# Will this change to a Trainium2 kernel pass its check?

The kernel runs 4 model parts in a row (aimv2, gmlpb, mamba370, rnnt) on the 8 cores of one Trainium2 chip. It is written with Tile and Bass and kept as a source tree under src/, which a build step joins into one file. The check builds it, runs it in the instruction-level simulator with the race detector on, and compares the outputs with a reference. The source before the change passes.

## The change

~~~diff
--- a/src/aimv2/mlp.py
+++ b/src/aimv2/mlp.py
@@ -1,11 +1,14 @@
 from concourse import bass
 from src.aimv2.config import DK, HT, LOADS
 from src.common.env import ACT, ALU
-from src.common.tables import EXP_TANH, LOG_EXP, use
+from src.common.tables import EXP_TANH, LOG_EXP, WITH_TANH, use
 N = 96
 COLS = 128 * HT
+C_UNITS = (0, 2, 0, 1, 1, 3, 0, 1, 1, 2, 0)
 def silu_times(env, out, tmp, gate, up):
     nc = env.nc
+    if env.act_table not in WITH_TANH:
+        use(env, EXP_TANH)
     nc.scalar.activation(out=tmp, in_=gate, func=ACT.Tanh, scale=0.5)
     nc.vector.scalar_tensor_tensor(out=tmp, in0=tmp, scalar=1.0, in1=gate, op0=ALU.add, op1=ALU.mult)
     nc.vector.scalar_tensor_tensor(out=out, in0=tmp, scalar=0.5, in1=up, op0=ALU.mult, op1=ALU.mult)
@@ -33,12 +36,13 @@
             for j in range(2):
                 for k in range(DK):
                     nc.tensor.matmul(ps[:, j], w[:, j, k, 128 * i : 128 * i + 128], h2[:, :, k, :], start=k == 0, stop=k == DK - 1)
-            env.background("c", 0 if m == 0 else 2 if m + 1 == HT else 1)
+            env.background("c", C_UNITS[m])
             silu_times(env, self.hid[:, m], env.tile("act_ab")[:], ps[:, 0], ps[:, 1])
         use(env, LOG_EXP)
         steps = self.project(0, (2, 3))
-        for _ in range(3):
+        for _ in range(5):
             next(steps)
+        env.background("c", 3)
         env.background("rest", 2)
         next(steps)
         return self.y0T
@@ -48,9 +52,8 @@
         for m in range(HT):
             for d in range(4):
                 nc.tensor.matmul(accs[d // 2][:, d % 2], self.down[half][:, m, 128 * d : 128 * d + 128], self.hid[:, m], start=m == 0 and d % 2 == 0, stop=m == HT - 1 and d % 2 == 1)
-            if m == HT // 2:
+            if m % 3 == 2 or m == HT - 1:
                 yield
-        yield
         mine, theirs, got = env.tile(f"part_own{half}"), env.tile(f"part_peer{half}"), env.exchange.tiles[f"part_got{half}"]
         for j, acc in enumerate(accs):
             cut = slice(2 * j, 2 * j + 2)
--- a/src/aimv2/mlp_tp.py
+++ b/src/aimv2/mlp_tp.py
@@ -9,13 +9,14 @@
 class MlpTp:
     def __init__(self, env):
         self.env = env
-    def load(self):
-        env, ins = self.env, self.env.ins
-        self.w, self.w_dn = env.tile("w_guC"), env.tile("w_dnC")
-        cols = bass.ds(env.pid * TP, TP)
+    def load_up(self):
+        env, ins, cols = self.env, self.env.ins, bass.ds(self.env.pid * TP, TP)
+        self.w = env.tile("w_guC")
         env.stream.weights(self.w, *((self.w[:, j], ins[f"aimv2_w_{key}"][:, cols].rearrange("(k p) h -> p k h", p=128)) for j, key in enumerate(("gate", "up"))))
+    def load_down(self):
+        env, self.w_dn = self.env, self.env.tile("w_dnC")
         for m, (h0, n) in enumerate(TP_TILES):
-            env.stream.load(self.w_dn[:n, m, :], ins["aimv2_w_down"][bass.ds(env.pid * TP + h0, n), :])
+            env.stream.load(self.w_dn[:n, m, :], env.ins["aimv2_w_down"][bass.ds(env.pid * TP + h0, n), :])
     def run(self, x2, h2):
         env, nc = self.env, self.env.nc
         (back,), all_h2 = env.boxes, env.exchange.tiles["h2_c_all"]
@@ -23,7 +24,7 @@
         yield
         hid = env.tile("hid_c")
         for m, (h0, n) in enumerate(TP_TILES):
-            ps = [env.bank(b, [128, CORES, C]) for b in (4, 5)]
+            ps = [env.bank(b, [128, CORES, C]) for b in ((4, 5) if m else (6, 7))]
             for j in range(2):
                 for k in range(DK):
                     nc.tensor.matmul(ps[j][:n], self.w[:, j, k, h0 : h0 + n], all_h2[:, :, k, :], start=k == 0, stop=k == DK - 1)
--- a/src/aimv2/oproj.py
+++ b/src/aimv2/oproj.py
@@ -1,6 +1,6 @@
 from src.aimv2.config import D, DK, HEADS, PARTS
 from src.common.env import ACT, ALU
-from src.common.norms import rsqrt
+from src.common.norms import rsqrt, rsqrt_slow
 HALF = DK // 2
 def products(env, part, w_o, got, banks):
     n = PARTS[part][0]
@@ -15,17 +15,20 @@
     nc, n = env.nc, PARTS[part][0]
     x2, xg, sq, rs = (env.tile(f"{k}_{part}") for k in ("x2", "xg", "sq", "rs"))
     h2 = env.exchange.tiles["h2_ab"] if part == "ab" else env.tile("h2_c")
-    total, cuts = env.bank(bank, [128, n]), [slice(HALF * j, HALF * j + HALF) for j in range(2)]
+    cuts = [slice(HALF * j, HALF * j + HALF) for j in range(2)]
     for cut, ps in zip(cuts, products):
         nc.vector.tensor_tensor(out=x2[:, cut], in0=ps[:], in1=xT[:, cut], op=ALU.add)
         nc.scalar.activation(out=sq[:, cut], in_=x2[:, cut], func=ACT.Square)
         for d in range(cut.start, cut.stop):
             nc.vector.tensor_scalar(out=xg[:, d, :], in0=x2[:, d, :], scalar1=vec.col("g_m", d), scalar2=None, op0=ALU.mult)
+    yield
+    total = env.bank(bank, [128, n])
     for d in range(DK):
         nc.tensor.matmul(total[:], env.consts.ones[:], sq[:, d, :], start=d == 0, stop=d == DK - 1)
-    rsqrt(env, rs[:], total[:], 1.0 / D)
+    (rsqrt if part == "ab" else rsqrt_slow)(env, rs[:], total[:], 1.0 / D)
+    yield
     own = h2[:, 0] if part == "ab" else h2[:]
     for cut in cuts:
         last = nc.vector.tensor_tensor(out=own[:, cut], in0=xg[:, cut], in1=rs[:].unsqueeze(1).to_broadcast([128, HALF, n]), op=ALU.mult)
-    return x2, h2, last
+    yield x2, h2, last
 
--- a/src/aimv2/plan.py
+++ b/src/aimv2/plan.py
@@ -23,11 +23,11 @@
         "w_dn1": Buf([128, HT, 512], BF16, "a_mlp", "a_down"),
         "hid_ab": Buf([128, HT, 2, 96], BF16, "a_mlp", "a_down"),
         "act_ab": Buf([128, 2, 96], F32, "a_mlp", "a_mlp2", 3),
-        "w_guC": Buf([128, 2, DK, 352], BF16, "g_in", "r_mlp"),
+        "w_guC": Buf([128, 2, DK, 352], BF16, "a_down", "r_mlp"),
         "w_dnC": Buf([128, 3, 1024], BF16, "g_in", "end"),
         "h2_c_all": Buf([128, 8, DK, 64], BF16, "start", "r_mlp"),
-        "act_c": Buf([128, 512], F32, "g_spat", "end", 2),
-        "hid_c": Buf([128, 3, 512], BF16, "g_spat", "end"),
+        "act_c": Buf([128, 512], F32, "g_in", "end", 2),
+        "hid_c": Buf([128, 3, 512], BF16, "g_in", "end"),
         "part_c": Buf([128, 8, DK, 64], BF16, "m_mix", "end"),
         "sums_c": Buf([128, 8, DK, 64], BF16, "m_out", "end"),
     }
--- a/src/aimv2/stages.py
+++ b/src/aimv2/stages.py
@@ -43,7 +43,7 @@
         self.vec.turn(4)
     def cross(self):
         env = self.env
-        self.x2, self.h2, sent = normed(env, "ab", products(env, "ab", self.w_o, self.got, (0, 1)), self.xT["ab"], self.vec, 2)
+        *_, (self.x2, self.h2, sent) = normed(env, "ab", products(env, "ab", self.w_o, self.got, (0, 1)), self.xT["ab"], self.vec, 2)
         env.exchange.swap(self.h2[:, 1], self.h2[:, 0])
         env.stream.hold(sent)
         self.mlp.load_down(1)
@@ -68,9 +68,10 @@
         for half in products(env, "c", self.w_o, got, (6, 7)):
             ps.append(half)
             yield
-        x2, h2, _ = normed(env, "c", ps, self.xT["c"], self.vec, 4)
-        yield
-        yield from self.tp.run(x2, h2)
+        for step in normed(env, "c", ps, self.xT["c"], self.vec, 6):
+            if step is None:
+                yield
+        yield from self.tp.run(*step[:2])
         for half in range(2):
             send(env, "c", rows(env, "c", self.tp.y0T, half, 5), half)
             yield
--- a/src/common/consts.py
+++ b/src/common/consts.py
@@ -8,7 +8,7 @@
     "pick": Buf([128, 4, 128], BF16, "start", LAST),
     "mean": Buf([128, 128], BF16, "start", LAST),
     "tri": Buf([128, 512], BF16, "start", LAST),
-    "causal": Buf([128, 128], F32, "start", LAST),
+    "after": Buf([128, 128], BF16, "start", LAST),
     "half": Buf([128, 2], F32, "start", LAST),
     "eps": Buf([128, 1], F32, "start", LAST),
 }
@@ -20,7 +20,7 @@
         nc.vector.memset(self.eps[:], 1e-05)
         self.half = env.tile("half")
         nc.vector.memset(self.half[:], -0.5)
-        self.ident, self.ones, self.tri, self.causal = (env.tile(n) for n in ("ident", "ones", "tri", "causal"))
+        self.ident, self.ones, self.tri, self.after = (env.tile(n) for n in ("ident", "ones", "tri", "after"))
         nc.gpsimd.memset(one[:], 1.0)
         nc.gpsimd.affine_select(out=self.ident[:], in_=one[:, :128], pattern=[[-1, 128]], compare_op=ALU.is_equal, fill=0.0, base=0, channel_multiplier=1)
         nc.gpsimd.affine_select(out=self.tri[:], in_=one[:], pattern=[[1, 512]], compare_op=ALU.is_ge, fill=0.0, base=0, channel_multiplier=-1)
@@ -29,6 +29,5 @@
         nc.gpsimd.tensor_scalar(out=self.mean[:], in0=one[:, :128], scalar1=1.0 / 512, scalar2=None, op0=ALU.mult)
         self.pick = env.tile("pick")
         nc.gpsimd.affine_select(out=self.pick[:], in_=one[:].rearrange("p (j m) -> p j m", j=4), pattern=[[-32, 4], [0, 128]], compare_op=ALU.is_equal, fill=0.0, base=0, channel_multiplier=1)
-        nc.gpsimd.memset(self.causal[:], 0.0)
-        nc.gpsimd.affine_select(out=self.causal[:], in_=self.causal[:], pattern=[[1, 128]], compare_op=ALU.is_ge, fill=-1e30, base=0, channel_multiplier=-1)
+        nc.gpsimd.affine_select(out=self.after[:], in_=one[:, :128], pattern=[[-1, 128]], compare_op=ALU.is_gt, fill=0.0, base=0, channel_multiplier=1)
 
--- a/src/common/norms.py
+++ b/src/common/norms.py
@@ -8,6 +8,9 @@
     n = in_.shape[0]
     env.nc.vector.tensor_scalar(out=out, in0=in_, scalar1=scale, scalar2=1e-05, op0=ALU.mult, op1=ALU.add)
     env.nc.gpsimd.tensor_tensor(out=out, in0=out, in1=env.consts.half[:n, : out.shape[1]], op=ALU.pow)
+def rsqrt_slow(env, out, in_, scale):
+    env.nc.vector.tensor_scalar(out=out, in0=in_, scalar1=scale, scalar2=1e-05, op0=ALU.mult, op1=ALU.add)
+    env.nc.gpsimd.tensor_tensor(out=out, in0=out, in1=env.consts.half[:, :1].to_broadcast(list(out.shape)), op=ALU.pow)
 def rms_scale(env, ps, sq, rs, x, nk, size):
     nc = env.nc
     nc.scalar.activation(out=sq, in_=x, func=ACT.Square)
--- a/src/common/tables.py
+++ b/src/common/tables.py
@@ -1,5 +1,6 @@
 LOG_EXP, EXP_TANH = "natural_log_exp_and_others", "exp_and_others"
 GELU, SILU, SIGMOID = "gelu_apprx_tanh_and_others", "silu_and_others", "sigmoid_and_others"
+WITH_TANH = (EXP_TANH, GELU, SILU, SIGMOID)
 def use(env, name):
     if getattr(env, "act_table", None) != name:
         env.act_table = name
--- a/src/gmlpb/spatial.py
+++ b/src/gmlpb/spatial.py
@@ -9,6 +9,6 @@
         add_row(env, ps[:].rearrange("p c n -> p (c n)"), prm.short, cut, 0, start=True, stop=False)
         for r in range(CORES):
             nc.tensor.matmul(ps[:], side[:, r, P * h : P * h + P], prm.w_posT[:, r, cut], start=False, stop=r == CORES - 1)
-        nc.scalar.copy(out=mixed[:, :, h, at : at + n], in_=ps[:])
-    return mixed
+        sent = nc.scalar.copy(out=mixed[:, :, h, at : at + n], in_=ps[:])
+    return mixed, sent
 
--- a/src/gmlpb/stages.py
+++ b/src/gmlpb/stages.py
@@ -14,7 +14,8 @@
         env, nc, vec = self.env, self.env.nc, self.prm.vec
         h, tmp = env.tile("g_h"), [env.tile(f"g_ln_{n}") for n in ("c", "sq", "rs")]
         for step, _ in enumerate(layer_norm(env, env.banks([0, 1]), h[:], env.y0T[:, :DK, :], tmp, DK, D)):
-            env.background("c", step)
+            env.background("rest", 1)
+            env.background("c", 1 - step)
         for k in range(DK):
             g, b = vec.col("g_a", k), vec.col("b_a", k)
             if k % 2:
@@ -22,6 +23,7 @@
             else:
                 nc.vector.tensor_scalar(out=h[:, k, :], in0=h[:, k, :], scalar1=g, scalar2=b, op0=ALU.mult, op1=ALU.add)
         use(env, GELU)
+        env.background("c", 2)
         self.h = h
     def project(self, first_rows):
         env = self.env
@@ -33,14 +35,15 @@
         env.background("rest", 1)
         gate_half(env, self.prm, self.h, self.u, 0, CT // 2, (2, 3))
         first_rows()
-        env.background("c", 2)
+        env.background("c", 3)
     def spatial(self):
         env = self.env
-        mixed = spatial(env, self.prm, self.side)
+        mixed, sent = spatial(env, self.prm, self.side)
         env.exchange.broadcast(self.got[:].rearrange("p (r h) n -> p r h n", r=CORES), mixed[:], rearrange="R p S h n -> S p R h n")
-        env.background("c", 1)
+        env.stream.hold(sent)
         gate_half(env, self.prm, self.h, self.u, CT // 2, CT, (0, 1, 2))
         env.background("rest", 1)
+        env.background("c", 3)
     def finish(self):
         self.env.y1 = out_proj(self.env, self.prm, self.u, self.got)
     def emit(self):
--- a/src/mamba370/decay.py
+++ b/src/mamba370/decay.py
@@ -12,9 +12,18 @@
             for a in range(b + 1):
                 nc.tensor.matmul(ps[:, b, :], tri[:, 128 * (b - a) : 128 * (b - a) + 128], self.da[:, a, :], start=a == 0, stop=a == b)
         nc.vector.tensor_scalar(out=self.minus_run[:], in0=ps[:], scalar1=-1.0, scalar2=None, op0=ALU.mult)
-    def along(self, h, bank):
-        nc, ps = self.env.nc, self.env.bank(bank, [128, T])
+    def later(self):
+        env, shape = self.env, [128, TILES, 128]
+        self.after = env.tile("m_after")
+        for h in range(MYH):
+            env.nc.vector.tensor_tensor(out=self.after[:, h], in0=env.consts.after[:].unsqueeze(1).to_broadcast(shape), in1=self.da[:, :, h : h + 1].to_broadcast(shape), op=ALU.mult)
+    def exponents(self, h, banks):
+        nc, tri, rest = self.env.nc, self.env.consts.tri, T - 128
+        near, far = (self.env.bank(b, [128, n]) for b, n in zip(banks, (T, rest)))
         for a in range(TILES):
-            nc.tensor.matmul(ps[:, 128 * a :], self.da[:, a, h : h + 1].to_broadcast([128, 128]), self.env.consts.tri[:, : T - 128 * a], start=a == 0, stop=a == TILES - 1)
-        return ps
+            nc.tensor.matmul(near[:, 128 * a : 128 * a + 128], self.after[:, h, a, :], tri[:, :128], start=True, stop=True)
+        for a in range(TILES):
+            at, n = (0, rest) if a == 0 else (128 * (a - 1), T - 128 * a)
+            nc.tensor.matmul(far[:, at:], self.da[:, a, h : h + 1].to_broadcast([128, 128]), tri[:, T - n :] if a == 0 else tri[:, :n], start=a == 0, stop=a == TILES - 1)
+        return near, far
 
--- a/src/mamba370/mix.py
+++ b/src/mamba370/mix.py
@@ -8,35 +8,31 @@
         self.env, self.prm, self.proj, self.decay = env, prm, proj, decay
         self.ut = proj.u[:, :, 3:]
         self.send, self.cb, self.vdt = (env.tile(f"m_{n}") for n in ("send", "cb", "vdt"))
-        self.run, self.arg, self.link = {}, {}, {}
+        self.exps, self.link = {}, {}
     def pairs(self):
-        nc, ut, cb = self.env.nc, self.ut, self.cb
+        nc, ut, cb, tri = self.env.nc, self.ut, self.cb, self.env.consts.tri
         for b in range(TILES):
             ps, n = self.env.bank(6 + b % 2, [128, T]), T - 128 * b
             nc.tensor.matmul(ps[:, :n], ut[:, 2, 128 * b : 128 * b + 128], ut[:, 3, 128 * b :], start=True, stop=True)
-            nc.vector.tensor_copy(out=cb[:, 128 * b : 128 * b + 128], in_=ps[:, :128])
+            nc.vector.tensor_tensor(out=cb[:, 128 * b : 128 * b + 128], in0=ps[:, :128], in1=tri[:, :128], op=ALU.mult)
             if b in REST:
                 at, w = REST[b]
                 nc.vector.tensor_copy(out=cb[:, at : at + w], in_=ps[:, 128:n])
     def values(self):
         nc = self.env.nc
         for b in range(TILES):
-            ps = self.env.bank(6 + b % 2, [128, 2, 128], BF16)
+            ps = self.env.bank(b % 2, [128, 2, 128], BF16)
             for c in range(2):
                 nc.tensor.transpose(out=ps[:, c, :], in_=self.ut[:, c, 128 * b : 128 * b + 128], identity=self.env.consts.ident[:])
             dt = self.proj.dt[:, b, :].unsqueeze(2).to_broadcast([128, MYH, E])
             nc.vector.tensor_tensor(out=self.vdt[:, b].rearrange("p (h e) -> p h e", e=E), in0=ps[:].rearrange("p c (h e) -> p (c h) e", e=E), in1=dt, op=ALU.mult)
-    def masked(self, h, bank):
-        env, nc = self.env, self.env.nc
-        self.run[h], self.arg[h] = self.decay.along(h, bank), env.tile("m_arg")
-        for b in range(TILES):
-            cut = slice(128 * b, 128 * b + 128)
-            nc.vector.scalar_tensor_tensor(out=self.arg[h][:, cut], in0=self.run[h][:, cut], scalar=self.decay.minus_run[:, b, h : h + 1], in1=env.consts.causal[:], op0=ALU.add, op1=ALU.add)
+    def exponents(self, h):
+        self.exps[h] = self.decay.exponents(h, (2, 3) if h % 2 == 0 else (6, 7))
     def fade(self, h):
-        nc, fade = self.env.nc, self.env.tile("m_fade")
-        nc.scalar.activation(out=fade[:, :T], in_=self.arg[h][:], func=ACT.Exp)
+        nc, fade, (near, far) = self.env.nc, self.env.tile("m_fade"), self.exps[h]
+        nc.scalar.activation(out=fade[:, :T], in_=near[:], func=ACT.Exp)
         for b, (at, n) in REST.items():
-            nc.scalar.activation(out=fade[:, at : at + n], in_=self.run[h][:, T - n :], func=ACT.Exp, bias=self.decay.minus_run[:, b, h : h + 1])
+            nc.scalar.activation(out=fade[:, at : at + n], in_=far[:, T - 128 - n :], func=ACT.Exp, bias=self.decay.minus_run[:, b, h : h + 1])
         self.link[h] = fade
     def product(self, h, rows):
         nc, fade = self.env.nc, self.link[h]
@@ -51,16 +47,17 @@
         env, nc = self.env, self.env.nc
         accs = [env.bank(c, [128, T]) for c in range(2)]
         use(env, EXP_TANH)
-        self.fade(0)
+        for h in range(2):
+            self.fade(h)
         for c in range(2):
             nc.tensor.matmul(accs[c][:], self.prm.skip[:, c, :], self.ut[:, c, :], start=True, stop=False)
         for h in range(MYH):
-            if h + 1 < MYH:
-                self.fade(h + 1)
             if h + 2 < MYH:
-                self.masked(h + 2, 2 + h % 2)
-            env.background("c", 2 if h else 3)
+                self.exponents(h + 2)
             self.product(h, accs[h // 2][E * (h % 2) : E * (h % 2) + E])
+            if h + 2 < MYH:
+                self.fade(h + 2)
+                env.background("w_o", 1)
             if h % 2:
                 c = h // 2
                 for out, view in zip(seq_views(self.send[:, :, c]), ("seq", "rest")):
--- a/src/mamba370/norm_in.py
+++ b/src/mamba370/norm_in.py
@@ -12,6 +12,5 @@
     ps, hT, dims = env.bank(1, [128, DK, A], BF16), env.tile("m_h"), h[:].rearrange("t (p k) -> t k p", k=DK)
     for k in range(DK):
         nc.tensor.transpose(out=ps[:, k, :], in_=dims[:, k, :], identity=env.consts.ident[:A, :A])
-    nc.vector.tensor_copy(out=hT[:], in_=ps[:])
-    return hT
+    return hT, nc.vector.tensor_copy(out=hT[:], in_=ps[:])
 
--- a/src/mamba370/out.py
+++ b/src/mamba370/out.py
@@ -15,7 +15,7 @@
         for d in range(DK):
             at = 128 * (DK * j + d)
             for k in range(KT):
-                nc.tensor.matmul(ps[:, d, :], self.prm.w_o[:, k, at : at + 128], self.flat[:, k, :], start=k == 0, stop=k == KT - 1)
+                nc.tensor.matmul(ps[:, d, :], self.prm.w_o[k][:, at : at + 128], self.flat[:, k, :], start=k == 0, stop=k == KT - 1)
                 if k % 8 == 7:
                     yield
         ins = nc.vector.tensor_tensor(out=y[:], in0=ps[:], in1=self.rs[:].unsqueeze(1).to_broadcast([128, DK, A]), op=ALU.mult)
--- a/src/mamba370/params.py
+++ b/src/mamba370/params.py
@@ -6,7 +6,7 @@
 from src.mamba370.config import COLS, DK, E, INNER, MYH, TAPS, VAL, WIDTH
 class Params:
     def __init__(self, env):
-        self.env, self.ins = env, env.ins
+        self.env, self.ins, self.w_o = env, env.ins, []
     def load_small(self):
         env, load, ins, pid = self.env, self.env.stream.aside, self.ins, self.env.nc.gpsimd.partition_id()
         taps = ins["mamba370_taps"]
@@ -28,11 +28,11 @@
         srcs = [("val", w_u[:, bass.ds(env.pid * VAL, VAL)]), ("pg", w_u[:, INNER : INNER + 256]), ("gate", ins["mamba370_w_z"][:, :])]
         moves = [(COLS[key], half, src[512 * half : 512 * half + 512, :].rearrange("(p k) c -> p k c", k=DK)) for key, src in srcs for half in range(2)]
         env.stream.weights(self.raw, *((self.raw[:, half, :, c : c + n], src) for (c, n), half, src in moves))
-    def load_out(self, first, last):
-        if first == 0:
-            self.w_o = self.env.tile("m_w_o")
-        w_o = self.ins["mamba370_w_o"].rearrange("(k p) d -> p k d", p=128)
-        self.env.stream.weights(self.w_o, (self.w_o[:, first:last, :], w_o[:, first:last, :]))
+    def load_out(self, half):
+        w, src = self.env.tile(f"m_w_o{half}"), self.ins["mamba370_w_o"].rearrange("(k p) d -> p k d", p=128)
+        n = w.shape[1]
+        self.env.stream.weights(w, (w[:], src[:, n * half : n * half + n, :]))
+        self.w_o += [w[:, k, :] for k in range(n)]
     def prepare(self):
         env, nc, vec = self.env, self.env.nc, self.vec
         self.w, self.diag, self.skip, self.heads = (env.tile(f"m_{n}") for n in ("w", "diag", "skip", "heads"))
@@ -64,9 +64,9 @@
         for h in range(MYH):
             lo = E * (h % 2)
             nc.vector.tensor_scalar(out=self.skip[lo : lo + E, h // 2, :], in0=env.consts.ident[lo : lo + E, :], scalar1=heads[lo : lo + E, 2, h : h + 1], scalar2=None, op0=ALU.mult)
-    def prepare_out(self, first, last):
-        for k in range(first, last):
-            self.env.nc.vector.tensor_scalar(out=self.w_o[:, k, :], in0=self.w_o[:, k, :], scalar1=self.vec.col("g_o", k), scalar2=None, op0=ALU.mult)
+    def prepare_out(self, half):
+        for k in range(8 * half, 8 * half + 8):
+            self.env.nc.vector.tensor_scalar(out=self.w_o[k], in0=self.w_o[k], scalar1=self.vec.col("g_o", k), scalar2=None, op0=ALU.mult)
             if k % 2:
                 yield
 
--- a/src/mamba370/plan.py
+++ b/src/mamba370/plan.py
@@ -15,7 +15,8 @@
         "m_heads": Buf([128, 3, MYH], F32, "g_in", "m_mix"),
         "tiny_row": Buf([128, 3 * MYH], BF16, "start", "m_in"),
         "m_skip": Buf([128, 2, 128], BF16, "g_in", "m_mix"),
-        "m_w_o": Buf([128, INNER // 128, OUT], BF16, "m_in", "r_rec"),
+        "m_w_o0": Buf([128, INNER // 256, OUT], BF16, "g_spat", "r_rec"),
+        "m_w_o1": Buf([128, INNER // 256, OUT], BF16, "m_in", "r_rec"),
         "m_junk": Buf([64, 512], BF16, "m_in", "m_in"),
         "m_rs": Buf([64, 1], F32, "m_in", "m_in"),
         "m_h_rows": Buf([64, 512], BF16, "m_in", "m_in"),
@@ -29,7 +30,7 @@
         "m_run_r": Buf([128, TILES, MYH], F32, "m_in", "m_mix"),
         "m_cb": Buf([128, PACK], BF16, "m_in", "m_mix"),
         "m_vdt": Buf([128, TILES, VAL], BF16, "m_in", "m_mix"),
-        "m_arg": Buf([128, T], F32, "m_mix", "m_mix", 3),
+        "m_after": Buf([128, MYH, TILES, 128], BF16, "m_in", "m_mix"),
         "m_fade": Buf([128, PACK], BF16, "m_mix", "m_mix", 3),
         "m_send": Buf([128, 8, 2, 64], BF16, "m_mix", "m_out"),
         "m_got": Buf([128, 8, 2, 64], BF16, "start", "r_rec"),
--- a/src/mamba370/project.py
+++ b/src/mamba370/project.py
@@ -17,7 +17,7 @@
     def softplus(self, out, in_):
         env, nc, shape = self.env, self.env.nc, [128, TILES, MYH]
         x, e = env.tile("m_sp0"), env.tile("m_sp1")
-        env.stream.hold(nc.vector.tensor_tensor(out=x[:], in0=in_, in1=self.prm.heads[:, 0:1, :].to_broadcast(shape), op=ALU.add))
+        nc.vector.tensor_tensor(out=x[:], in0=in_, in1=self.prm.heads[:, 0:1, :].to_broadcast(shape), op=ALU.add)
         nc.vector.scalar_tensor_tensor(out=e[:], in0=x[:], scalar=-1.0, in1=x[:], op0=ALU.mult, op1=ALU.min)
         use(env, LOG_EXP)
         nc.scalar.activation(out=e[:], in_=e[:], func=ACT.Exp)
--- a/src/mamba370/stages.py
+++ b/src/mamba370/stages.py
@@ -11,7 +11,10 @@
         self.env, self.prm = env, Params(env)
     def enter(self):
         env, self.h_all = self.env, self.env.exchange.tiles["m_h_all"]
-        env.exchange.broadcast(self.h_all[:], norm_in(env)[:], repeat="R p k n -> S p R k n")
+        h, sent = norm_in(env)
+        env.exchange.broadcast(self.h_all[:], h[:], repeat="R p k n -> S p R k n")
+        env.stream.hold(sent)
+        self.prm.load_out(1)
         self.rows = spread(env, env.y1)
     def scan(self):
         env, prm = self.env, self.prm
@@ -25,13 +28,16 @@
         d.by_row()
         for c in (2, 3, 0, 1):
             conv(env, prm, p.u, c)
+        d.later()
+        env.background("w_o", 3)
         m = Mix(env, prm, p, d)
+        p.banks = env.banks([0, 1])
         for c in (4, 5):
             p.channels(c)
         m.pairs()
-        for h in range(2):
-            m.masked(h, 2 + h)
+        m.exponents(0)
         m.values()
+        m.exponents(1)
         m.heads()
         self.got = env.exchange.tiles["m_got"]
         env.exchange.broadcast(self.got[:], m.send[:], rearrange="R p S c n -> S p R c n")
--- a/src/rnnt/recur.py
+++ b/src/rnnt/recur.py
@@ -29,8 +29,8 @@
         nc.vector.tensor_tensor(out=trail[:, :, i, :], in0=d[:], in1=n[:], op=ALU.add)
         nc.vector.tensor_tensor(out=state[:], in0=d[:], in1=n[:], op=ALU.add)
         old = state[:]
-        bg("y2", 1)
-        bg("c", (0, 0, 1, 1, 1, 1, 1, 1, 2, 3)[i])
+        bg("c", (1, 1, 1, 1, 1, 1, 1, 0, 2, 3)[i])
+        bg("y2", (0, 0, 0, 0, 0, 1, 1, 3, 3, 2)[i])
     use(env, LOG_EXP)
     return trail
 
--- a/src/schedule.py
+++ b/src/schedule.py
@@ -44,29 +44,29 @@
             gmlpb.prm.load_in()
             bg.add("rest", aimv2.rest())
             aimv2.feed_forward()
+            aimv2.tp.load_up()
             mamba.prm.load()
-            gmlpb.prm.load_out()
             gmlpb.norm()
             gmlpb.project(aimv2.first_rows)
-            aimv2.tp.load()
+            gmlpb.prm.load_out()
+            aimv2.tp.load_down()
             bg.add("m", mamba.prm.prepare())
             bg("m", 5)
-            warm(env, 5, 2)
             gmlpb.spatial()
-            warm(env, 6, 3)
+            mamba.prm.load_out(0)
             gmlpb.finish()
+            bg("c", 2)
             mamba.enter()
             gmlpb.emit()
             bg.finish("rest")
             bg.finish("m")
-            bg("c", 6)
+            bg("c", 4)
+            for half in range(2):
+                bg.add("w_o", mamba.prm.prepare_out(half))
             mamba.scan()
-            mamba.prm.load_out(0, 16)
             rnnt.prm.fetch("w_in", "w_back")
-            for _ in mamba.prm.prepare_out(0, 16):
-                pass
-            bg("c", 9)
-            warm(env, 6, 3)
+            bg.finish("w_o")
+            bg("c", 5)
             mamba.finish()
             rnnt.prm.fetch("w_o")
             stores = chain(*(box.thirds() for box in (env.y0_boxes["ab", 0], env.y0_boxes["ab", 1], env.outbox[1])))
~~~

## Review

The change moves background steps in src/schedule.py. In what order do the stages and background steps run there before the change?

~~~text
$ cat -n src/schedule.py | sed -n '1,79p'
1	from itertools import chain, zip_longest
2	from concourse import mybir
3	from src.aimv2 import mlp_tp
4	from src.aimv2 import plan as aimv2_plan
5	from src.aimv2.emit import boxes, store_c
6	from src.aimv2.stages import Aimv2
7	from src.common import consts, vectors
8	from src.common.background import Background, warm
9	from src.common.env import Env
10	from src.common.exchange import Exchange
11	from src.common.pipeline import Pipeline
12	from src.common.sends import Outbox
13	from src.common.stream import Stream
14	from src.gmlpb import plan as gmlpb_plan
15	from src.gmlpb.stages import Gmlpb
16	from src.mamba370 import plan as mamba_plan
17	from src.mamba370.stages import Mamba
18	from src.rnnt import plan as rnnt_plan
19	from src.rnnt.stages import Rnnt
20	E = mybir.EngineType
21	STAGES = "start a_norm a_qkv a_att a_oproj a_mlp a_mlp2 a_down g_in g_spat g_out m_in m_mix m_out r_in r_rec r_mlp end".split()
22	REMOTE = "got_ab got_c h2_ab part_got0 part_got1 g_side_all g_got h2_c_all m_h_all m_x_rows m_got".split()
23	def run(tc, ins, outs):
24	    bufs = consts.BUFS | aimv2_plan.bufs() | gmlpb_plan.bufs() | mamba_plan.bufs() | rnnt_plan.bufs()
25	    with Env(tc, ins, outs, STAGES, bufs) as env:
26	        env.stream, env.background, env.pipeline = Stream(env), Background(), Pipeline(env)
27	        env.y0_boxes, env.outbox = boxes(env), {i: Outbox(env, f"y{i}", outs[i][:, :]) for i in (1, 2, 3)}
28	        bg = env.background
29	        env.boxes = mlp_tp.boxes(env)
30	        env.exchange = Exchange(env, REMOTE, [o.box for o in (*env.y0_boxes.values(), *env.outbox.values())] + env.boxes, 20)
31	        with env.exchange.open(), tc.manual_schedule(engines={E.PE, E.Activation, E.DVE, E.SP, E.Pool}):
32	            vectors.clear_rows(env, ("aimv2", "gmlpb", "mamba", "rnnt", "long_row", "short_row", "tiny_row"))
33	            env.consts = consts.Consts(env)
34	            aimv2, gmlpb, mamba, rnnt = Aimv2(env), Gmlpb(env), Mamba(env), Rnnt(env)
35	            aimv2.attend(gmlpb.prm.load_early, lambda: [layer.prm.load_small() for layer in (gmlpb, mamba, rnnt)])
36	            gmlpb.prm.gains((5, 6, 7))
37	            aimv2.cross()
38	            stores = list(gmlpb.prm.turn_pos(range(4), (4, 5, 6, 7)))
39	            for keep in stores + list(gmlpb.prm.turn_pos((4, 5), (4, 5))):
40	                keep()
41	            gmlpb.prm.vec.turn(6)
42	            warm(env, 4, 4)
43	            gmlpb.prm.sort_pos()
44	            gmlpb.prm.load_in()
45	            bg.add("rest", aimv2.rest())
46	            aimv2.feed_forward()
47	            mamba.prm.load()
48	            gmlpb.prm.load_out()
49	            gmlpb.norm()
50	            gmlpb.project(aimv2.first_rows)
51	            aimv2.tp.load()
52	            bg.add("m", mamba.prm.prepare())
53	            bg("m", 5)
54	            warm(env, 5, 2)
55	            gmlpb.spatial()
56	            warm(env, 6, 3)
57	            gmlpb.finish()
58	            mamba.enter()
59	            gmlpb.emit()
60	            bg.finish("rest")
61	            bg.finish("m")
62	            bg("c", 6)
63	            mamba.scan()
64	            mamba.prm.load_out(0, 16)
65	            rnnt.prm.fetch("w_in", "w_back")
66	            for _ in mamba.prm.prepare_out(0, 16):
67	                pass
68	            bg("c", 9)
69	            warm(env, 6, 3)
70	            mamba.finish()
71	            rnnt.prm.fetch("w_o")
72	            stores = chain(*(box.thirds() for box in (env.y0_boxes["ab", 0], env.y0_boxes["ab", 1], env.outbox[1])))
73	            for _ in zip_longest(rnnt.prm.fetch_slowly("w_mup", "w_mdown"), stores):
74	                pass
75	            bg.add("y2", mamba.rest())
76	            rnnt.recur()
77	            env.outbox[2].store([lambda t: t[:, :]])
78	            store_c(env)
79	            rnnt.finish()
~~~

Which steps does the background chain named c take in src/aimv2/stages.py, and in which banks?

~~~text
$ cat -n src/aimv2/stages.py | sed -n '1,76p'
1	from src.aimv2.attention import in_background, pipelined
2	from src.aimv2.config import PARTS
3	from src.aimv2.emit import rows, send
4	from src.aimv2.mlp import Mlp
5	from src.aimv2.mlp_tp import MlpTp
6	from src.aimv2.norm_in import NormIn, own_x, own_xT
7	from src.aimv2.oproj import normed, products
8	from src.aimv2.qkv import Qkv
9	from src.common.vectors import Vectors
10	class Aimv2:
11	    def __init__(self, env):
12	        self.env, ins = env, env.ins
13	        self.vec = Vectors(env, "aimv2", [("g_m", ins["aimv2_g_m"], 128)])
14	        self.qkv, self.mlp, self.tp = Qkv(env), Mlp(env), MlpTp(env)
15	    def attend(self, load_pos, load_small):
16	        env, qkv = self.env, self.qkv
17	        norm = NormIn(env, qkv)
18	        norm.load([0, 1])
19	        qkv.load_gain()
20	        for key, tiles in (("k", (2, 3)), ("q", (4, 5)), ("v", (6, 7, 8, 9))):
21	            qkv.load(key)
22	            norm.load(tiles)
23	        env.load_pid()
24	        own = {"ab": own_x(env, "ab")}
25	        self.vec.load(env.stream.load)
26	        for i in range(2):
27	            self.mlp.load_up(i)
28	        self.w_o, self.got, self.mix = env.tile("w_o"), env.exchange.tiles["got_ab"], {p: env.tile(f"mix_{p}") for p in PARTS}
29	        env.stream.weights(self.w_o, (self.w_o[:], env.ins["aimv2_w_o"].rearrange("(k p) d -> p k d", p=128)))
30	        own["c"] = own_x(env, "c")
31	        load_pos()
32	        self.mlp.load_up(2, (0,))
33	        self.xT = {}
34	        norm.run(lambda: self.xT.update(ab=own_xT(env, "ab", own["ab"], 0)))
35	        load_small()
36	        for n, sent in pipelined(env, qkv, [(self.mix["ab"], i) for i in range(6)] + [(self.mix["c"], i) for i in (6, 7)]):
37	            if n == 6:
38	                env.exchange.broadcast(self.got[:], self.mix["ab"][:], rearrange="R p S k -> S p R k")
39	                env.stream.hold(sent)
40	                self.mlp.load_up(2, (1,))
41	                self.mlp.load_down(0)
42	        self.xT["c"] = own_xT(env, "c", own["c"], 3)
43	        self.vec.turn(4)
44	    def cross(self):
45	        env = self.env
46	        self.x2, self.h2, sent = normed(env, "ab", products(env, "ab", self.w_o, self.got, (0, 1)), self.xT["ab"], self.vec, 2)
47	        env.exchange.swap(self.h2[:, 1], self.h2[:, 0])
48	        env.stream.hold(sent)
49	        self.mlp.load_down(1)
50	        env.background.add("c", in_background(env, self.qkv, self.mix["c"], (8, 9)))
51	        env.background.add("c", self.rest_of_c())
52	    def feed_forward(self):
53	        self.env.y0T = self.mlp.run(self.h2, self.x2)
54	        self.env.stream.hold(self.mlp.sent)
55	    def first_rows(self):
56	        self.env.y0_rows = rows(self.env, "ab", self.env.y0T, 0, 3)
57	    def rest(self):
58	        env = self.env
59	        yield from self.mlp.project(1, (4, 5))
60	        send(env, "ab", env.y0_rows, 0)
61	        send(env, "ab", rows(env, "ab", env.y0T, 1, 7), 1)
62	        yield
63	    def rest_of_c(self):
64	        env, got = self.env, self.env.exchange.tiles["got_c"]
65	        env.exchange.broadcast(got[:], self.mix["c"][:], rearrange="R p S k -> S p R k")
66	        yield
67	        ps = []
68	        for half in products(env, "c", self.w_o, got, (6, 7)):
69	            ps.append(half)
70	            yield
71	        x2, h2, _ = normed(env, "c", ps, self.xT["c"], self.vec, 4)
72	        yield
73	        yield from self.tp.run(x2, h2)
74	        for half in range(2):
75	            send(env, "c", rows(env, "c", self.tp.y0T, half, 5), half)
76	            yield
~~~

src/aimv2/stages.py lines 66 to 76 show chain c: products in banks 6 and 7, normed, tp.run, then rows in bank 5. Hazards to decide: lifetimes in arena slots, and banks 4 to 7 shared by background steps. What does src/aimv2/mlp_tp.py yield, and when?

~~~text
$ cat -n src/aimv2/mlp_tp.py | sed -n '1,50p'
1	from concourse import bass
2	from src.aimv2.config import DK, TP, TP_TILES
3	from src.aimv2.mlp import silu_times
4	from src.common.arena import BF16
5	from src.common.env import ALU
6	from src.common.tokens import C, CORES
7	def boxes(env):
8	    return [env.nc.dram_tensor("part_c_box", [CORES, 128, DK, C], BF16)]
9	class MlpTp:
10	    def __init__(self, env):
11	        self.env = env
12	    def load(self):
13	        env, ins = self.env, self.env.ins
14	        self.w, self.w_dn = env.tile("w_guC"), env.tile("w_dnC")
15	        cols = bass.ds(env.pid * TP, TP)
16	        env.stream.weights(self.w, *((self.w[:, j], ins[f"aimv2_w_{key}"][:, cols].rearrange("(k p) h -> p k h", p=128)) for j, key in enumerate(("gate", "up"))))
17	        for m, (h0, n) in enumerate(TP_TILES):
18	            env.stream.load(self.w_dn[:n, m, :], ins["aimv2_w_down"][bass.ds(env.pid * TP + h0, n), :])
19	    def run(self, x2, h2):
20	        env, nc = self.env, self.env.nc
21	        (back,), all_h2 = env.boxes, env.exchange.tiles["h2_c_all"]
22	        env.exchange.broadcast(all_h2[:], h2[:], repeat="R p k n -> S p R k n")
23	        yield
24	        hid = env.tile("hid_c")
25	        for m, (h0, n) in enumerate(TP_TILES):
26	            ps = [env.bank(b, [128, CORES, C]) for b in (4, 5)]
27	            for j in range(2):
28	                for k in range(DK):
29	                    nc.tensor.matmul(ps[j][:n], self.w[:, j, k, h0 : h0 + n], all_h2[:, :, k, :], start=k == 0, stop=k == DK - 1)
30	                    if k % 4 == 3:
31	                        yield
32	            silu_times(env, hid[:n, m, :], env.tile("act_c")[:n], *(p[:n].rearrange("p r c -> p (r c)") for p in ps))
33	            yield
34	        banks, part = env.banks([4, 5]), env.tile("part_c")
35	        for d in range(DK):
36	            ps = banks.tile([128, CORES, C])
37	            for m, (_, n) in enumerate(TP_TILES):
38	                nc.tensor.matmul(ps[:], self.w_dn[:n, m, 128 * d : 128 * d + 128], hid[:n, m, :], start=m == 0, stop=m == 2)
39	            nc.scalar.copy(out=part[:, :, d, :], in_=ps[:])
40	            yield
41	        sums, self.y0T = env.tile("sums_c"), env.tile("y0T_c")
42	        env.exchange.broadcast(back[:], part[:], rearrange="R p S d n -> S R p d n")
43	        env.stream.load(sums[:].rearrange("p r d n -> p r (d n)"), back[:].rearrange("r p d n -> p r (d n)"))
44	        yield
45	        ps = env.bank(4, [128, DK, C])
46	        for r in range(CORES):
47	            nc.tensor.matmul(ps[:], env.consts.ident[:], sums[:, r], start=r == 0, stop=r == CORES - 1)
48	            yield
49	        nc.vector.tensor_tensor(out=self.y0T[:], in0=ps[:], in1=x2[:], op=ALU.add)
50	        yield
~~~

src/aimv2/mlp_tp.py lines 23 to 50 gave the yields and banks 4 and 5; after the change the first m uses banks 6 and 7. How many steps does in_background in src/aimv2/attention.py take, and in which banks?

~~~text
$ cat -n src/aimv2/attention.py | sed -n '25,89p'
25	    def turn(self):
26	        nc, self.ps = self.env.nc, [self.env.bank(b, [128, 8, 128], BF16) for b in self.t_banks]
27	        for h, ps in enumerate(self.ps):
28	            for j in range(HALF):
29	                nc.tensor.transpose(out=ps[:, j, :], in_=self.p[:, 128 * (HALF * h + j) : 128 * (HALF * h + j + 1)], identity=self.env.consts.ident[:])
30	            nc.vector.tensor_copy(out=self.pt[:, HALF * h : HALF * h + HALF, :], in_=ps[:, :HALF, :])
31	    def values(self):
32	        nc = self.env.nc
33	        self.acc = self.ps[1][:, HALF : HALF + 2, :].rearrange("p a b -> p (a b)").bitcast(F32)
34	        for j in range(TILES):
35	            nc.tensor.matmul(self.acc, self.pt[:, j, :], self.qkv.v[:, j, :], start=j == 0, stop=j == TILES - 1)
36	    def inverse(self):
37	        self.env.nc.vector.reciprocal(out=self.inv, in_=self.total)
38	    def divide(self):
39	        self.o = self.env.tile("att_o")
40	        self.env.nc.scalar.activation(out=self.o[:], in_=self.acc, func=ACT.Copy, scale=self.inv)
41	    def turn_back(self, bank):
42	        self.back = bank[:, HALF + 2, :]
43	        self.env.nc.tensor.transpose(out=self.back, in_=self.o[:], identity=self.env.consts.ident[:])
44	    def emit(self):
45	        self.sent = self.env.nc.scalar.copy(out=self.out, in_=self.back.rearrange("p (c n) -> p c n", c=self.out.shape[1]))
46	def pipelined(env, qkv, jobs):
47	    blocks = [Block(env, qkv, mix, i, 3 * (n % 2), (6, 7)) for n, (mix, i) in enumerate(jobs)]
48	    for b in blocks[:2]:
49	        b.scores()
50	        b.top_of_row()
51	    blocks[0].exp()
52	    qkv.values_left()
53	    blocks[1].exp()
54	    qkv.queries_left()
55	    for n, b in enumerate(blocks):
56	        if n and n + 1 < len(blocks):
57	            blocks[n + 1].exp()
58	        b.turn()
59	        b.inverse()
60	        if n:
61	            blocks[n - 1].turn_back(b.ps[0])
62	        if n + 2 < len(blocks):
63	            blocks[n + 2].scores()
64	            blocks[n + 2].top_of_row()
65	        b.values()
66	        if n:
67	            blocks[n - 1].emit()
68	        b.divide()
69	        yield n, n and blocks[n - 1].sent
70	    b.turn_back(b.ps[1])
71	    b.emit()
72	    yield n + 1, b.sent
73	def in_background(env, qkv, mix, tiles):
74	    for i in tiles:
75	        b = Block(env, qkv, mix, i, 4, (7, 3))
76	        b.scores()
77	        b.top_of_row()
78	        yield
79	        b.exp()
80	        yield
81	        b.turn()
82	        yield
83	        b.values()
84	        b.inverse()
85	        b.divide()
86	        yield
87	        b.turn_back(b.ps[1])
88	        b.emit()
89	        yield
~~~

Lines 73 to 89 of attention.py give five yields a block, each block built with bank 4 and the transpose banks 7 and 3. Step counts and banks 6 and 7 are open hazards. Which remaining steps does chain c receive in src/rnnt?

~~~text
$ grep -rnE 'background|bg\(|banks|\.bank\(|hold\(|spread|def |yield|\buse\(' src/rnnt
src/rnnt/drive.py:3:def drive(env, prm):
src/rnnt/drive.py:6:        ps = env.bank(bank, [128, DK, T])
src/rnnt/params.py:5:    def __init__(self, env):
src/rnnt/params.py:7:    def fetch(self, *keys):
src/rnnt/params.py:12:    def fetch_slowly(self, *keys):
src/rnnt/params.py:19:                yield
src/rnnt/params.py:20:    def load_small(self):
src/rnnt/params.py:27:    def prepare(self):
src/rnnt/params.py:30:        self.h0T, ps = env.tile("r_h0T"), env.bank(2, [128, DK, SEQS], BF16)
src/rnnt/stages.py:6:    def __init__(self, env):
src/rnnt/stages.py:8:    def recur(self):
src/rnnt/stages.py:11:    def finish(self):
src/rnnt/recur.py:4:def recur(env, prm, drive):
src/rnnt/recur.py:5:    nc, trail, bg = env.nc, env.tile("r_trail"), env.background
src/rnnt/recur.py:6:    use(env, SIGMOID)
src/rnnt/recur.py:13:            ps = env.bank(bank, [128, DK, SEQS])
src/rnnt/recur.py:32:        bg("y2", 1)
src/rnnt/recur.py:33:        bg("c", (0, 0, 1, 1, 1, 1, 1, 1, 2, 3)[i])
src/rnnt/recur.py:34:    use(env, LOG_EXP)
src/rnnt/mlp.py:2:from src.common.background import warm
src/rnnt/mlp.py:7:def mlp(env, prm, trail):
src/rnnt/mlp.py:8:    nc, col, banks, bg = env.nc, prm.vec.col, env.banks([0, 1, 2, 3]), env.background
src/rnnt/mlp.py:11:    ps = banks.tile([128, DK, T])
src/rnnt/mlp.py:19:            norm = layer_norm(env, banks, h[:], xb[:], [env.tile(f"r_ln_{n}") for n in ("c", "sq", "rs")], DK, D)
src/rnnt/mlp.py:32:    up(env, prm, h, hid, [banks.tile([128, T]) for _ in range(4)])
src/rnnt/mlp.py:34:        ps = banks.tile([128, T])
src/rnnt/mlp.py:39:def up(env, prm, h, hid, tiles):
src/rnnt/mlp.py:41:    def product(m):
src/rnnt/mlp.py:42:        def run(ps):
src/rnnt/mlp.py:47:    def copy(m):
src/rnnt/mlp.py:52:def emit(env, y3T):
src/rnnt/mlp.py:53:    nc, ps, y = env.nc, env.bank(0, [T, DK, 128], BF16), env.tile("y3")
src/rnnt/plan.py:4:def bufs():
~~~

In src/rnnt the only printed step takers are lines 32 and 33 of recur.py, while mlp.py line 8 binds bg. The changed counts seem to leave steps of chain c over. How does src/rnnt/mlp.py use bg and banks?

~~~text
$ cat -n src/rnnt/mlp.py | sed -n '1,59p'
1	from src.common.arena import BF16
2	from src.common.background import warm
3	from src.common.env import ACT, ALU
4	from src.common.norms import layer_norm
5	from src.common.tokens import seq_parts
6	from src.rnnt.config import D, DK, HT, T
7	def mlp(env, prm, trail):
8	    nc, col, banks, bg = env.nc, prm.vec.col, env.banks([0, 1, 2, 3]), env.background
9	    x, xb, h, hid, y3T = (env.tile(n) for n in ("r_x", "r_xb", "r_h", "r_hid", "y3T"))
10	    flat = trail[:].rearrange("p k i j -> p k (i j)")
11	    ps = banks.tile([128, DK, T])
12	    for d in range(DK):
13	        for k in range(DK):
14	            nc.tensor.matmul(ps[:, d, :], prm.w_o[:, k, 128 * d : 128 * d + 128], flat[:, k, :], start=k == 0, stop=k == DK - 1)
15	    for out in (xb, x):
16	        for d in range(DK):
17	            nc.vector.scalar_tensor_tensor(out=out[:, d, :], in0=ps[:, d, :], scalar=col("b_o", d), in1=env.y2T[:, d, :T], op0=ALU.add, op1=ALU.add)
18	        if out is xb:
19	            norm = layer_norm(env, banks, h[:], xb[:], [env.tile(f"r_ln_{n}") for n in ("c", "sq", "rs")], DK, D)
20	            next(norm)
21	            warm(env, 4, 6)
22	            next(norm)
23	            warm(env, 5, 6)
24	    for _ in norm:
25	        pass
26	    for d in range(DK):
27	        if d % 2:
28	            nc.scalar.activation(out=h[:, d, :], in_=h[:, d, :], func=ACT.Identity, scale=col("g_m", d), bias=col("b_m", d))
29	        else:
30	            nc.vector.tensor_scalar(out=h[:, d, :], in0=h[:, d, :], scalar1=col("g_m", d), scalar2=col("b_m", d), op0=ALU.mult, op1=ALU.add)
31	    bg.finish("c")
32	    up(env, prm, h, hid, [banks.tile([128, T]) for _ in range(4)])
33	    for d in range(DK):
34	        ps = banks.tile([128, T])
35	        for k in range(HT):
36	            nc.tensor.matmul(ps[:], prm.w_mdown[:, k, 128 * d : 128 * d + 128], hid[:, k, :], start=k == 0, stop=k == HT - 1)
37	        nc.vector.scalar_tensor_tensor(out=y3T[:, d, :], in0=ps[:], scalar=col("b_mdown", d), in1=x[:, d, :], op0=ALU.add, op1=ALU.add)
38	    return y3T
39	def up(env, prm, h, hid, tiles):
40	    nc, col = env.nc, prm.vec.col
41	    def product(m):
42	        def run(ps):
43	            for k in range(DK):
44	                ins = nc.tensor.matmul(ps[:], prm.w_mup[:, k, 128 * m : 128 * m + 128], h[:, k, :], start=k == 0, stop=k == DK - 1)
45	            return ins
46	        return run
47	    def copy(m):
48	        if m % 2:
49	            return lambda eng, ps: eng.activation(out=hid[:, m, :], in_=ps[:], func=ACT.Relu, bias=col("b_mup", m))
50	        return lambda eng, ps: eng.tensor_scalar(out=hid[:, m, :], in0=ps[:], scalar1=col("b_mup", m), scalar2=0.0, op0=ALU.add, op1=ALU.max)
51	    env.pipeline.run("mup", tiles, [(("dve", "act")[m % 2], product(m), copy(m)) for m in range(HT)], [h, hid, prm.w_mup, prm.vec.cols])
52	def emit(env, y3T):
53	    nc, ps, y = env.nc, env.bank(0, [T, DK, 128], BF16), env.tile("y3")
54	    for d in range(DK):
55	        nc.tensor.transpose(out=ps[:, d, :], in_=y3T[:, d, :], identity=env.consts.ident[:])
56	    nc.vector.tensor_copy(out=y[:], in_=ps[:].rearrange("p k d -> p (k d)"))
57	    parts = seq_parts(y)
58	    env.outbox[3].send(parts, own=False)
59	    env.outbox[3].store([lambda t: t[:, :].rearrange("(i s) d -> i s d", s=48)[:, 6:, :]], parts)
~~~

mlp.py line 31 finishes chain c inside mlp, while schedule.py line 78 calls store_c before rnnt.finish. Does src/rnnt/stages.py run mlp in recur or in finish?

~~~text
$ cat -n src/rnnt/stages.py | sed -n '1,12p'
1	from src.rnnt.drive import drive
2	from src.rnnt.mlp import emit, mlp
3	from src.rnnt.params import Params
4	from src.rnnt.recur import recur
5	class Rnnt:
6	    def __init__(self, env):
7	        self.env, self.prm = env, Params(env)
8	    def recur(self):
9	        self.prm.prepare()
10	        self.trail = recur(self.env, self.prm, drive(self.env, self.prm))
11	    def finish(self):
12	        emit(self.env, mlp(self.env, self.prm, self.trail))
~~~

stages.py lines 11 and 12 put mlp, and so bg.finish, in finish, after store_c. If chain c then lacks steps, the last send of y0 comes after store_c. What do store_c and send in src/aimv2/emit.py do?

~~~text
$ cat -n src/aimv2/emit.py | sed -n '1,20p'
1	from src.aimv2.config import PARTS
2	from src.common.arena import BF16
3	from src.common.sends import Outbox
4	from src.common.tokens import A, B, B0, C, C0, CORES
5	def rows(env, part, y0T, half, bank):
6	    nc, n = env.nc, PARTS[part][0]
7	    ps, y = env.bank(bank, [n, 4, 128], BF16), env.tile(f"y0_{part}{half}")
8	    for k in range(4):
9	        nc.tensor.transpose(out=ps[:, k, :], in_=y0T[:, 4 * half + k, :], identity=env.consts.ident[:])
10	    nc.vector.tensor_copy(out=y[:], in_=ps[:].rearrange("p k d -> p (k d)"))
11	    return y
12	def boxes(env):
13	    rows = {"ab": slice(0, C0), "c": slice(C0, C0 + CORES * C)}
14	    return {(p, h): Outbox(env, f"y0_{p}{h}", env.outs[0][r, 512 * h : 512 * h + 512]) for p, r in rows.items() for h in range(2)}
15	def send(env, part, y, half):
16	    places = {"ab": ((0, A, 0), (A, B, B0)), "c": ((0, C, 0),)}[part]
17	    env.y0_boxes[part, half].send([(y[at : at + n, :], lambda out, r, n=n, base=base: out[base + n * r : base + n * r + n, :]) for at, n, base in places])
18	def store_c(env):
19	    for half in range(2):
20	        env.y0_boxes["c", half].store([lambda t: t[:, :]])
~~~

How does src/common/sends.py tie a store to the send it waits for?

~~~text
$ cat -n src/common/sends.py | sed -n '1,35p'
1	from concourse import mybir
2	from concourse.replica_groups import get_cc_xor_peer_info
3	from src.common.arena import BF16
4	from src.common.exchange import ARMS, POOL
5	from src.common.tokens import CORES
6	SP = mybir.EngineType.SP
7	INCS = sum(get_cc_xor_peer_info(r, r).peer_dma_mask.bit_count() for r in range(1, CORES))
8	class Outbox:
9	    def __init__(self, env, name, out):
10	        self.env, self.out = env, out
11	        self.box = env.nc.dram_tensor(f"outbox_{name}", list(out.shape), BF16)
12	    def send(self, parts, own=True):
13	        env, box, x = self.env, self.box, self.env.exchange
14	        sem = x.sem()
15	        for arm in env.tc.SwitchCoreId([POOL], n=ARMS):
16	            rank = arm.logical % CORES
17	            for rows, view in parts:
18	                if rank:
19	                    x.point(arm.logical, rank, view(box, rank), rows, sem)
20	                elif own:
21	                    env.nc.gpsimd.dma_start(out=view(box, 0), in_=rows)
22	            if rank == 0:
23	                x.cc.wait_inc(sem, INCS * len(parts), acquire=[box[:, :]])
24	    def thirds(self):
25	        n = self.out.shape[0] // 3
26	        for i in range(3):
27	            self.store([lambda t: t[n * i : n * i + n, :]])
28	            yield
29	    def store(self, views, rows=()):
30	        for arm in self.env.tc.SwitchCoreId([SP], n=ARMS):
31	            if arm.logical % CORES == 0:
32	                for src, view in rows:
33	                    self.env.nc.sync.dma_start(out=view(self.out, 0), in_=src)
34	                for view in views:
35	                    self.env.nc.sync.dma_start(out=view(self.out), in_=view(self.box))
~~~

The lines gave SP stores of the box in store_c, and sends in rest_of_c; with recur and mlp.py line 31, the new counts fall short at store_c. Where do the libraries define wait_inc, and where do they cover reads of unwritten DRAM?

~~~text
$ grep -rnE 'def wait_inc|[Uu]ninitiali[sz]ed|uninit(ialized)?_?(read|mem|dram)|never written|no writer|read before|before any write' lib/concourse
(library or docs, not printed)
~~~

The grep pointed to wait_inc at tile.py line 727 and to a check of uninitialized reads in bass_interp_rust.pyi. What does tile.py say wait_inc orders for the tensors it names, reads ahead of it included?

~~~text
$ cat -n lib/concourse/tile.py | sed -n '720,798p'
(library or docs, not printed)
~~~

By tile.py lines 739 to 742, what this core reads or writes later in the buffers of acquire= is held until the peers' data is there; a read traced ahead of wait_inc is not among the accesses named. Which values fix the counts: the sizes DK and TP_TILES, and the cores?

~~~text
$ grep -rnE '^(DK|HT|TP|D,|D |CORES|A,|LOADS|HEADS|STEPS|SEQS)|, DK|TP_TILES =|for i in|for bank|rest\(|p.banks|for name' src
src/aimv2/stages.py:26:        for i in range(2):
src/aimv2/stages.py:36:        for n, sent in pipelined(env, qkv, [(self.mix["ab"], i) for i in range(6)] + [(self.mix["c"], i) for i in (6, 7)]):
src/aimv2/stages.py:57:    def rest(self):
src/aimv2/config.py:2:T, D, DK = 1280, 1024, 8
src/aimv2/config.py:3:HEADS, E = 8, 128
src/aimv2/config.py:9:TP_TILES = [(0, 128), (128, 128), (256, 96)]
src/aimv2/config.py:10:LOADS = [(0, 4), (4, 4), (8, 3)]
src/aimv2/norm_in.py:2:from src.aimv2.config import D, DK, PARTS, TILES
src/aimv2/norm_in.py:15:        for i in tiles:
src/aimv2/norm_in.py:34:            ps, dims = self.banks.tile([128, DK, 128], BF16), xn[:].rearrange("t (p k) -> t k p", k=DK)
src/aimv2/norm_in.py:72:    ps = env.bank(bank, [128, DK, rows], BF16)
src/aimv2/mlp_tp.py:8:    return [env.nc.dram_tensor("part_c_box", [CORES, 128, DK, C], BF16)]
src/aimv2/mlp_tp.py:45:        ps = env.bank(4, [128, DK, C])
src/aimv2/plan.py:9:        "g_a16": Buf([128, DK], BF16, "start", "a_norm"),
src/aimv2/plan.py:10:        "g_a": Buf([128, DK], F32, "start", "a_norm"),
src/aimv2/plan.py:12:        "hT": Buf([128, DK, T], BF16, "a_norm", "a_att"),
src/aimv2/plan.py:13:        "w_qkv": Buf([128, 3, DK, E], BF16, "start", "a_att"),
src/aimv2/plan.py:26:        "w_guC": Buf([128, 2, DK, 352], BF16, "g_in", "r_mlp"),
src/aimv2/plan.py:28:        "h2_c_all": Buf([128, 8, DK, 64], BF16, "start", "r_mlp"),
src/aimv2/plan.py:31:        "part_c": Buf([128, 8, DK, 64], BF16, "m_mix", "end"),
src/aimv2/plan.py:32:        "sums_c": Buf([128, 8, DK, 64], BF16, "m_out", "end"),
src/aimv2/plan.py:35:        b[f"w_gu{i}"] = Buf([128, 2, DK, 128 * n], BF16, "a_norm", "a_mlp" if i == 0 else "a_mlp2")
src/aimv2/plan.py:40:            f"xT_{part}": Buf([128, DK, n], BF16, "a_norm" if part == "ab" else "a_att", up),
src/aimv2/plan.py:43:            f"x2_{part}": Buf([128, DK, n], F32, o, end),
src/aimv2/plan.py:44:            f"xg_{part}": Buf([128, DK, n], BF16, o, up),
src/aimv2/plan.py:45:            f"sq_{part}": Buf([128, DK, n], BF16, o, up),
src/aimv2/plan.py:47:            f"h2_{part}": Buf([128, 2, DK, n] if part == "ab" else [128, DK, n], BF16, "start" if part == "ab" else o, up),
src/aimv2/plan.py:48:            f"y0T_{part}": Buf([128, DK, n], BF16, "a_mlp" if part == "ab" else "m_out", end),
src/aimv2/attention.py:74:    for i in tiles:
src/aimv2/oproj.py:1:from src.aimv2.config import D, DK, HEADS, PARTS
src/schedule.py:27:        env.y0_boxes, env.outbox = boxes(env), {i: Outbox(env, f"y{i}", outs[i][:, :]) for i in (1, 2, 3)}
src/schedule.py:45:            bg.add("rest", aimv2.rest())
src/schedule.py:75:            bg.add("y2", mamba.rest())
src/common/tokens.py:1:CORES = 8
src/common/tokens.py:2:A, B, C = 64, 32, 64
src/common/sends.py:26:        for i in range(3):
src/common/arena.py:19:    for name, b in sorted(bufs.items(), key=key):
src/common/stream.py:7:        self.ring = [env.tc.alloc_semaphore(f"stream{i}") for i in range(RING)]
src/common/stream.py:16:            pieces += [(dst[:, i : min(k, i + step), :], src[:, i : min(k, i + step), :]) for i in range(0, k, step)]
src/common/background.py:18:    for i in range(n):
(96 lines in all)
~~~

The simulator's report on an early read of unwritten DRAM stays unread. The counts of chain c and the order of store_c decide. Does the check stop on the unordered read of the y0 boxes?

## Verdict

1. Chain c before: in_background 2 x 5 = 10 yields; rest_of_c 1 + 2 + 1, tp.run 1 + 15 + 8 + 1 + 8 + 1 = 34, sends 2: 50. Steps given before store_c: 11 + 1 + 2 + 1 + 6 + 9 + 9 + 11 = 50, so both sends preceded it.
2. After the change rest_of_c yields twice in its loop over normed, where it had one yield after it, so 51. Steps given now: C_UNITS 11, then 3, norm 1 + 2, project 3, spatial 3, schedule.py 2 + 4 + 5, recur 12: 46.
3. schedule.py line 78 runs store_c before rnnt.finish; bg.finish("c") stands in rnnt/mlp.py line 31. Five steps, both sends of y0 included, now follow the store.
4. wait_inc in sends.py line 23 names the box in acquire=, so what rank 0 reads or writes there afterwards waits for the arrivals (tile.py lines 739 to 742), and the store is traced ahead of it. The SP read of both c boxes on rank 0 has no wait against the peers' writes: a data race. The report might be of unwritten DRAM instead; this was not settled.
5. Closed: near and far cover the old exponents, with tri masking cb; exps banks 2, 3, 6, 7 are read by fade before reuse; w_o is last used at step 13, in feed_forward.
6. Open: w_dn1 and hid_ab die at a_down, yet project(1) reads them in gmlpb.norm after mamba.prm.load; their offsets against g_in tiles were not computed. A shared byte would likely deadlock.

Forecast: data race.

## The check

~~~text
tile_stack_aimv2_gmlpb_mamba370_rnnt.py: 51 modules, 1787 lines
E   concourse.bass_interp.WorkerRaceCondition: Worker process crashed during simulation: 1 (exit code 1)
E   Worker 1 raised bass_rust.RaceCondition: Multi-core race on outbox_y0_c0: prior op issued by core 2, current op issued by core 0 (detected on core 0)
E   READ(outbox_y0_c0) without proper synchronization with prior op WRITE(outbox_y0_c0) that updates collective_16_88 to 16, but this READ only waited on collective_16_88 >= 0. The current op is SDMA packets on HWDGE queue of SP (qSPDynamicHW) engines 0,1,2,3,4,5,6,7,8,9,10,11,12,13,14,15 (#156 on engine 0).
E   Prior Instruction I-5507 :  PL RemoteDMAHostgenTriggerAnt wait:S[monotonic_255]>=R[Pool_monotonic_255_cnt] out=[dt.bfloat16@outbox_y0_c0_set+65536:[[1, 1], [1, 32768]]] in=[dt.bfloat16@y0_c0_0_5493_set:[[512, 64], [1, 512]]] local_sem_update=SyncUpdate(sync_type='semaphore', id=149, ant_name='DMAHOSTGEN1_88', update_mode='sem-add-imm', update_value=16, update_reg=None) dma_engine_masks=[65535] alu_ops=[0] n_srcs=[1] n_dsts=[1] dst_core_ids=[4] dst_routing_ids=[0] dst_write_sems=[124] dst_write_sem_names=['collective_16_88'] src_core_ids=[256] src_read_sems=[256] src_read_sem_names=['']  layer=timed_kernel
E   Current Instruction I-5393 :  SP DMACopy wait:S[DMAHW6_88]>=64 out=[dt.bfloat16@out_0_set+786432:[[1024, 512], [1, 512]]] in=[dt.bfloat16@outbox_y0_c0_set:[[512, 512], [1, 512]]] queue=qSPDynamicHW mode=Copy oob_is_err=True cce_op=AluOpType.bypass single_packet=False ant_dge_precooked=False  update:S[DMAHW6_88]+=16 layer=timed_kernel
E   Prior WRITE AP: PhysicalAccessPattern(ap=[[1, 1], [1, 32768]], offset=65536, dtype=dt.bfloat16, dynamic_ap_info=None, memref='outbox_y0_c0', memsetref='outbox_y0_c0_set', shape_register=None, bass_ap=None)
E   Current READ AP: PhysicalAccessPattern(ap=[[512, 512], [1, 512]], offset=0, dtype=dt.bfloat16, dynamic_ap_info=None, memref='outbox_y0_c0', memsetref='outbox_y0_c0_set', shape_register=None, bass_ap=None)
E   Shadow view of prior WRITE:2518
E   Shadow view of current READ:2543
E   Prior Instruction Traceback:
E     File "test_sim_stack_aimv2_gmlpb_mamba370_rnnt.py", line 1161, in test_tile_stack_aimv2_gmlpb_mamba370_rnnt
E       _rtest()
E     File "test_sim_stack_aimv2_gmlpb_mamba370_rnnt.py", line 867, in test_tile_stack_aimv2_gmlpb_mamba370_rnnt
E       _ret = tile_stack_aimv2_gmlpb_mamba370_rnnt_kernel(tc, ins, outs)
E     File "src/main.py:6, in tile_stack_aimv2_gmlpb_mamba370_rnnt_kernel
E       schedule__run(tc, ins, outs)
E     File "src/schedule.py:79, in schedule__run
E       rnnt.finish()
E     File "src/rnnt/stages.py:12, in finish
E       rnnt_mlp__emit(self.env, rnnt_mlp__mlp(self.env, self.prm, self.trail))
E     File "src/rnnt/mlp.py:31, in rnnt_mlp__mlp
E       bg.finish("c")
E     File "src/common/background.py:15, in finish
E       self(name, 10**6)
E     File "src/common/background.py:10, in __call__
E       next(chain[0])
E     File "src/aimv2/stages.py:76, in rest_of_c
E       aimv2_emit__send(env, "c", aimv2_emit__rows(env, "c", self.tp.y0T, half, 5), half)
E     File "src/aimv2/emit.py:17, in aimv2_emit__send
E       env.y0_boxes[part, half].send([(y[at : at + n, :], lambda out, r, n=n, base=base: out[base + n * r : base + n * r + n, :]) for at, n, base in places])
E     File "src/common/sends.py:19, in send
E       x.point(arm.logical, rank, view(box, rank), rows, sem)
E     File "src/common/exchange.py:31, in point
E       self.cc.remote_dma(dst, src, remote_sem=sem, pid=peer.peer_pid, routing_id=peer.peer_routing_id, dma_engine_mask=peer.peer_dma_mask)
E     File "concourse/tile.py", line 1128, in remote_dma
E   Current Instruction Traceback:
E     File "test_sim_stack_aimv2_gmlpb_mamba370_rnnt.py", line 1161, in test_tile_stack_aimv2_gmlpb_mamba370_rnnt
E       _rtest()
E     File "test_sim_stack_aimv2_gmlpb_mamba370_rnnt.py", line 867, in test_tile_stack_aimv2_gmlpb_mamba370_rnnt
...
E       env.y0_boxes["c", half].store([lambda t: t[:, :]])
E     File "src/common/sends.py:35, in store
E       self.env.nc.sync.dma_start(out=view(self.out), in_=view(self.box))
E   caused by RuntimeError: in instruction I-5393: OpDebugInfo(OpDebugInfoData { op_name: None, tensorizer_id: None, filename: Some("tile_stack_aimv2_gmlpb_mamba370_rnnt.py"), lineno: Some(166), bass_funcname: Some("common_sends__Outbox.store"), kernel_name: Some("test_tile_stack_aimv2_gmlpb_mamba370_rnnt:timed_kernel"), 
1 failed
~~~

## Finding the cause

The output confirmed the order that was worked out: the store of schedule.py line 78, which reads outbox_y0_c0, is traced before the send made from mlp.py line 31. Is that order the whole cause, or does the check then stop at the offsets of w_dn1 and hid_ab, still not computed?

The message names outbox_y0_c0: a SP DMACopy from sends.py line 35 (store, on core 0) reads it having waited for collective_16_88 at 0, against a remote write of core 2 that raises that semaphore to 16. The writing send was traced from bg.finish("c") at rnnt/mlp.py line 31, inside rnnt.finish, schedule.py line 79; the read comes from store_c at line 78. Chain c has 51 steps since rest_of_c passes on two yields of normed instead of making one after it, while the changed calls (C_UNITS and 3 in mlp.py, gmlpb, schedule.py, the tuple in recur.py) give 46. Steps 47 to 51, sends included, are therefore traced after the store, and wait_inc orders later readers. Before the change 50 steps of 50 had run. The lowered counts set the race off.

~~~diff
--- a/src/schedule.py
+++ b/src/schedule.py
@@ -75,6 +75,7 @@
             bg.add("y2", mamba.rest())
             rnnt.recur()
             env.outbox[2].store([lambda t: t[:, :]])
+            bg.finish("c")
             store_c(env)
             rnnt.finish()
 
~~~

The five remaining steps of chain c, with both sends and their wait_inc, are traced ahead of store_c, so both stores wait for the arrivals and the race on outbox_y0_c0 should be gone. The kernel likely passes; the run already got past the build with the w_dn1 placement.

~~~text
tile_stack_aimv2_gmlpb_mamba370_rnnt.py: 51 modules, 1788 lines
Relative error of output 0 in the simulator: 3.546e-03
Relative error of output 1 in the simulator: 5.654e-03
Relative error of output 2 in the simulator: 7.380e-03
Relative error of output 3 in the simulator: 8.677e-03
1 passed
~~~

## Why

In the changed kernel, rest_of_c in src/aimv2/stages.py yields twice in its loop over normed instead of once after it, so chain c has 51 steps, while the calls traced before store_c supply 46. The last five, with both sends of y0 part c and their wait_inc, were traced from bg.finish("c") at src/rnnt/mlp.py line 31, after store_c. The run raised RaceCondition on outbox_y0_c0: the SP copy on core 0 had waited for collective_16_88 >= 0, while the write issued by core 2 updates it to 16. With bg.finish("c") placed before store_c, the check passed. In these runs the kernel raced with the sends of chain c traced after store_c and passed with them traced before it, as in the source before the change, where all 50 steps came first.

Read before the verdict: src/schedule.py:1-79, src/aimv2/stages.py:1-76, src/aimv2/mlp_tp.py:1-50, src/aimv2/attention.py:25-89, src/rnnt/mlp.py:1-59, src/rnnt/stages.py:1-12, src/aimv2/emit.py:1-20, src/common/sends.py:1-35, lib/concourse/tile.py:720-798.
